# Will this change to a Trainium2 kernel pass its check?

The kernel runs 3 model parts in a row (nomic, lumina, bloom560) on the 8 cores of one Trainium2 chip. It is written with Tile and Bass and kept as a source tree under src/, which a build step joins into one file. The check builds it, runs it in the instruction-level simulator with the race detector on, and compares the outputs with a reference. The source before the change passes.

## The change

~~~diff
--- a/src/common/attention.py
+++ b/src/common/attention.py
@@ -1,6 +1,5 @@
 from typing import Any, Callable, NamedTuple
 from src.common.kinds import ACT, ALU, AX, BF, EXP_SET, F32, P
-LEAD = 1
 WARM = 4
 class Block(NamedTuple):
     q: Any
@@ -62,84 +61,88 @@
         slot, ps = self.next_st()
         for t in range(n):
             last = nc.tensor.matmul(ps[64:65, t * P : (t + 1) * P], low[:, t : t + 1], self.consts.ident, start=True, stop=True)
-        turned = self.free["low", i % 2] = pipe.mark("tensor", last)
+        self.turned = self.free["low", i % 2] = pipe.mark("tensor", last)
+        self.turned_at = slot
+    def copy_rows(self, b):
+        nc, pipe, slot = self.nc, self.pipe, self.turned_at
         engine = "vector" if self.single else "scalar"
         copy = nc.vector.tensor_copy if self.single else nc.scalar.copy
-        pipe.wait(engine, turned)
-        self.ready = self.free["st", slot] = pipe.mark(engine, copy(b.q[64:65, b.q0 : b.q0 + b.w], ps[64:65, : b.w]))
+        pipe.wait(engine, self.turned)
+        self.ready = self.free["st", slot] = pipe.mark(engine, copy(b.q[64:65, b.q0 : b.q0 + b.w], self.st[slot][64:65, : b.w]))
     def next_st(self):
         slot = self.n_st % 2
         self.n_st += 1
         self.pipe.wait("tensor", self.free.get(("st", slot)))
         return slot, self.st[slot]
-    def block(self, i, blocks, units):
-        nc, pipe, tiles, b = self.nc, self.pipe, self.nk // P, blocks[i]
-        mix, prob, slots = self.mix[i % 2], self.prob[i % 2], []
-        mine, later = units.get(i + 1, []), units.get(i + 2, [])
-        def scores(t):
-            slot, ps = self.next_st()
-            pipe.wait("tensor", self.ready)
-            one = nc.tensor.matmul(ps[:, : b.w], b.k[:, t * P : (t + 1) * P], b.q[:, b.q0 : b.q0 + b.w], start=True, stop=True)
-            slots.append((slot, pipe.mark("tensor", one)))
-        def take(these, n):
-            for _ in range(min(n, len(these))):
-                these.pop(0)()
-        def due(t):
-            n, steps = len(mine) + sum(taken), tiles - 2
-            return min(n, -(-(t + 1) * n // steps)) - sum(taken)
-        taken = []
-        scores(0)
-        scores(1)
-        for t in range(tiles):
-            slot, done = slots[t]
-            pipe.wait("scalar", done, self.free.get(("prob", i % 2)) if t == 0 else None)
-            made = pipe.mark("scalar", nc.scalar.activation(prob[:, t, : b.w], self.st[slot][:, : b.w], ACT.Exp, scale=self.scale))
-            self.free["st", slot] = made
-            if t == 1 and i:
-                self.inverse(i - 1, blocks[i - 1])
-            if t == 3 and i:
-                self.store(i - 1, blocks[i - 1])
-            if t == tiles - 1 and i + 1 < len(blocks):
-                self.rows(i + 1, blocks[i + 1])
-            if t + 2 < tiles:
-                scores(t + 2)
+    def scores_t(self, b, t):
+        slot, ps = self.next_st()
+        self.pipe.wait("tensor", self.ready)
+        one = self.nc.tensor.matmul(ps[:, : b.w], b.k[:, t * P : (t + 1) * P], b.q[:, b.q0 : b.q0 + b.w], start=True, stop=True)
+        self.waiting.append((slot, self.pipe.mark("tensor", one)))
+    def step(self, i, b, t, tiles):
+        nc, pipe, (slot, done) = self.nc, self.pipe, self.waiting.pop(0)
+        mix, prob = self.mix[i % 2], self.prob[i % 2]
+        pipe.wait("scalar", done, self.free.get(("prob", i % 2)) if t == 0 else None)
+        made = pipe.mark("scalar", nc.scalar.activation(prob[:, t, : b.w], self.st[slot][:, : b.w], ACT.Exp, scale=self.scale))
+        self.free["st", slot] = made
+        def add():
             pipe.wait("tensor", made, self.free.get(("mix", i % 2)) if t == 0 else None)
             last = nc.tensor.matmul(mix[:, : b.w], b.v(t), prob[:, t, : b.w], start=t == 0, stop=t == tiles - 1)
-            n = due(t)
-            take(mine, n)
-            taken.append(n)
-        self.free["prob", i % 2] = pipe.mark("tensor", last)
-        take(later, LEAD)
-    def inverse(self, i, b):
-        nc, pipe = self.nc, self.pipe
-        good, sums = halves(b.top)
+            if t == tiles - 1:
+                self.free["prob", i % 2] = pipe.mark("tensor", last)
+        return add
+    def end(self, i, b, part):
+        nc, pipe, (good, sums) = self.nc, self.pipe, halves(b.top)
         mix, inv = self.mix[i % 2], self.inv[i % 2]
-        pipe.wait("scalar", self.free["prob", i % 2], self.free.get(("inv", i % 2)))
-        pipe.wait("scalar", pipe.mark("scalar", nc.scalar.activation(inv[good, : b.w], mix[sums, : b.w], ACT.Ln)))
-        self.inverted = pipe.mark("scalar", nc.scalar.activation(inv[good, : b.w], inv[good, : b.w], ACT.Exp, scale=-1.0))
-    def store(self, i, b):
-        good, _ = halves(b.top)
-        self.pipe.wait("vector", self.inverted)
-        last = self.pipe.mark("vector", b.store(self.nc.vector, self.mix[i % 2][good, : b.w], self.inv[i % 2][good, : b.w]))
-        self.free["mix", i % 2] = self.free["inv", i % 2] = last
-        self.stored[id(b.home)] = (b.home, last)
+        if part == 0:
+            pipe.wait("scalar", self.free["prob", i % 2], self.free.get(("inv", i % 2)))
+            self.inverted = pipe.mark("scalar", nc.scalar.activation(inv[good, : b.w], mix[sums, : b.w], ACT.Ln))
+        elif part == 1:
+            pipe.wait("scalar", self.inverted)
+            self.inverted = pipe.mark("scalar", nc.scalar.activation(inv[good, : b.w], inv[good, : b.w], ACT.Exp, scale=-1.0))
+        else:
+            pipe.wait("vector", self.inverted)
+            last = pipe.mark("vector", b.store(nc.vector, mix[good, : b.w], inv[good, : b.w]))
+            self.free["mix", i % 2] = self.free["inv", i % 2] = last
+            self.stored[id(b.home)] = (b.home, last)
     def run(self, blocks, beside=()):
         self.nc.scalar.preload_act_table_set(EXP_SET)
         for _ in range(WARM):
             self.nc.tensor.matmul(self.mix[1][:], self.consts.ident, self.consts.low[:].rearrange("p m n -> p (m n)"), start=True, stop=True)
-        units = {i: self.score_units(i, b) for i, b in enumerate(blocks)}
-        first, beside = units.pop(0), list(beside)
+        tiles, turn_at, self.waiting = self.nk // P, self.nk // P // 2, []
+        first, beside = self.score_units(0, blocks[0]), list(beside)
         for n, unit in enumerate(first):
             unit()
             while len(beside) > (len(first) - 1 - n) // 2:
                 beside.pop(0)()
+        plan = []
+        for i in range(1, len(blocks)):
+            units = self.score_units(i, blocks[i])
+            last = tiles * (i - 1) + turn_at - 2
+            plan += [(last - (len(units) - 1 - n) * tiles // len(units), unit) for n, unit in enumerate(units)]
+        def take(g):
+            while plan and plan[0][0] <= g:
+                plan.pop(0)[1]()
         self.rows(0, blocks[0])
-        for _ in range(min(LEAD, len(units[1]))):
-            units[1].pop(0)()
-        for i in range(len(blocks)):
-            self.block(i, blocks, units)
-        self.inverse(i, blocks[i])
-        self.store(i, blocks[i])
+        self.copy_rows(blocks[0])
+        take(-1)
+        steps = [(i, b, t) for i, b in enumerate(blocks) for t in range(tiles)]
+        for _, b, t in steps[:2]:
+            self.scores_t(b, t)
+        for g, (i, b, t) in enumerate(steps):
+            add = self.step(i, b, t, tiles)
+            if i and t in (0, 2, 3):
+                self.end(i - 1, blocks[i - 1], (0, 2, 3).index(t))
+            if t == turn_at + 1 and i + 1 < len(blocks):
+                self.copy_rows(blocks[i + 1])
+            if g + 2 < len(steps):
+                self.scores_t(*steps[g + 2][1:])
+            add()
+            take(g)
+            if t == turn_at and i + 1 < len(blocks):
+                self.rows(i + 1, blocks[i + 1])
+        for part in range(3):
+            self.end(i, b, part)
 def bufs(make, tag, nk, chunk, first, last):
     out = [make(f"{tag}_prob{i}", nk // P * 1024, first, last) for i in range(2)]
     out += [make(f"{tag}_inv{i}", 2048, first, last) for i in range(2)]
--- a/src/common/rope.py
+++ b/src/common/rope.py
@@ -29,12 +29,13 @@
                 self.nc.tensor.transpose(ps[:, r, :], self.wide[i][:, r0 + r, :], self.consts.ident)
             (copy or self.nc.vector.tensor_copy)(home[:, :, r0 : r0 + step], ps[:].rearrange("q r p -> q p r"))
         return self.tables[i]
-def turn(nc, arena, consts_turn, tag, raw, cos, sin, n):
+def turn(nc, arena, consts, tag, raw, cos, sin, n):
     ps = arena.bank("turn", [P, n])
-    nc.tensor.matmul(ps[:], consts_turn, raw, start=True, stop=True)
     a = arena.tile(tag + "_ta", [P, 512], BF, bufs=2)
     b = arena.tile(tag + "_tb", [P, 512], BF, bufs=2)
     nc.vector.tensor_tensor(a[:, :n], raw, cos, ALU.mult)
-    nc.vector.tensor_tensor(b[:, :n], ps[:], sin, ALU.mult)
-    return a[:, :n], b[:, :n]
+    nc.vector.tensor_tensor(b[:, :n], raw, sin, ALU.mult)
+    nc.tensor.matmul(ps[:], consts.ident, a[:, :n], start=True, stop=False)
+    nc.tensor.matmul(ps[:], consts.turn_half, b[:, :n], start=False, stop=True)
+    return ps
 
--- a/src/nomic/inputs.py
+++ b/src/nomic/inputs.py
@@ -7,12 +7,12 @@
     tiles = []
     for t in range(0, TILES, 2):
         pair = arena.tile(f"n_x{t}", [P, 2, DIM], BF)
-        stream.load(pair, [(pair[:], src[:, t : t + 2, :])], "scalar" if t % 4 else "sync")
+        stream.load(pair, [(pair[:], src[:, t : t + 2, :])])
         tiles += [pair[:, 0, :], pair[:, 1, :]]
     return tiles
 def load_heads(arena, stream, ins, keys):
     tiles = [arena.tile(f"n_w{k}", [P, CHUNKS, 192], BF) for k in keys]
-    return [stream.load(w, [(w[:], ins[f"nomic_w_{k}"].rearrange("(p c) n -> p c n", p=P))], "scalar") for k, w in zip(keys, tiles)]
+    return [stream.load(w, [(w[:], ins[f"nomic_w_{k}"].rearrange("(p c) n -> p c n", p=P))]) for k, w in zip(keys, tiles)]
 def turn_x(nc, arena, consts, tiles, xt, t):
     ps = arena.bank("xt", [P, CHUNKS, P], BF)
     for c in range(CHUNKS):
@@ -30,7 +30,7 @@
     nc.gpsimd.dma_start(out=rest[:], in_=x[bass.ds(pid * REST, REST), :])
     return main, rest
 def load_tables(arena, stream, ins):
-    return rope.load_tables(arena, stream, "n", ins["nomic_cos"], ins["nomic_sin"], TOKENS, "scalar")
+    return rope.load_tables(arena, stream, "n", ins["nomic_cos"], ins["nomic_sin"], TOKENS)
 def load_columns(nc, arena, ins):
     return vectors.Columns(nc, arena, "n_vec", [(k, ins["nomic_" + k]) for k in ("g_a", "b_a")])
 def load_rows(nc, arena, ins):
--- a/src/nomic/qkv.py
+++ b/src/nomic/qkv.py
@@ -30,11 +30,10 @@
         nc, (n0, w) = self.nc, SPANS[n]
         span = slice(n0, n0 + w)
         raw = self.raw[which, n][:, :w]
-        a, b = rope.turn(nc, self.arena, self.consts.turn_half, "n", raw, self.cos[:, span], self.sin[:, span], w)
+        ps = rope.turn(nc, self.arena, self.consts, "n", raw, self.cos[:, span], self.sin[:, span], w)
         homes = [x[0:64, span] for x in self.k] if which else [self.q[0][0:64, span], self.both[64:128, span]]
         for h, home in enumerate(homes):
-            rows = slice(64 * h, 64 * h + 64)
-            nc.vector.tensor_tensor(home, a[rows], b[rows], ALU.add)
+            nc.scalar.copy(home, ps[64 * h : 64 * h + 64])
     def shared_half(self):
         nc, high = self.nc, slice(64, 128)
         for at, lo, hi, n in ((128, 256, 768, 512), (0, 0, 128, 128)):
@@ -61,20 +60,18 @@
         def pick():
             for i in range(2):
                 nc.vector.tensor_scalar(self.pick[:, i, :], self.consts.ident, self.consts.mask[:, i : i + 1], None, ALU.mult)
-        side = {0: (lambda: select(0),), 3: (lambda: select(1),), 4: (pick,), 5: (lambda: select(2),)}
+        side = {0: (lambda: select(0),), 1: (lambda: select(1), lambda: base.widen(0)), 2: (lambda: base.widen(1), lambda: select(2)), 5: (pick,)}
         units = [(which, n) for which in (0, 1) for n in range(len(SPANS))]
         for u in range(len(units) + 2):
             for step in side.get(u, ()):
                 step()
             if u < len(units):
                 self.project(*units[u])
-            if u == 0:
-                base.widen(0)
+            if u == 1:
                 self.cos = base.turn(0, "tab")
-            if u == 1:
-                base.widen(1)
+                self.consts.finish()
+            if u == 2:
                 self.sin = base.turn(1, "tab")
-                self.consts.finish()
             if u == len(units):
                 self.shared_half()
             if u >= 2:
~~~

## Review

Nothing has been read yet beyond the change to attention.py, rope.py, inputs.py and qkv.py. Which files make up src/, and where do they lie?

~~~text
$ wc -l src/*
     1 src/NAME
    16 src/banks.py
    74 src/bloom560/attend.py
    23 src/bloom560/cache.py
     6 src/bloom560/config.py
    58 src/bloom560/inputs.py
    45 src/bloom560/mlp.py
    42 src/bloom560/plan.py
   206 src/build.py
    47 src/common/arena.py
   147 src/common/attention.py
    43 src/common/consts.py
    15 src/common/exchange.py
    47 src/common/gather.py
    54 src/common/glu.py
    11 src/common/kinds.py
    61 src/common/norm.py
    11 src/common/partner.py
    26 src/common/pipe.py
    14 src/common/project.py
    39 src/common/rope.py
    48 src/common/stream.py
    19 src/common/transpose.py
    29 src/common/vectors.py
    14 src/lumina/ahead.py
    24 src/lumina/attend.py
    10 src/lumina/config.py
    44 src/lumina/fold.py
    42 src/lumina/mix.py
    22 src/lumina/mlp.py
    63 src/lumina/modulation.py
    11 src/lumina/normed.py
     8 src/lumina/output.py
    52 src/lumina/plan.py
   103 src/lumina/qkv.py
    31 src/lumina/tables.py
    32 src/lumina/weights.py
    17 src/main.py
    36 src/nomic/attend.py
    10 src/nomic/config.py
    37 src/nomic/inputs.py
    33 src/nomic/mix.py
    46 src/nomic/plan.py
    81 src/nomic/qkv.py
    47 src/nomic/rest.py
    22 src/nomic/weights.py
   171 src/schedule.py
  2038 total
~~~

The tree has 47 files, with src/common/attention.py at 147 lines. How does the unchanged Attention class set up its slots, its low buffers, score_units and rows?

~~~text
$ cat -n src/common/attention.py | sed -n '1,78p'
1	from typing import Any, Callable, NamedTuple
2	from src.common.kinds import ACT, ALU, AX, BF, EXP_SET, F32, P
3	LEAD = 1
4	WARM = 4
5	class Block(NamedTuple):
6	    q: Any
7	    k: Any
8	    v: Callable
9	    q0: int
10	    w: int
11	    top: bool
12	    store: Callable
13	    home: Any = None
14	def halves(top):
15	    low, high = slice(0, 64), slice(64, 128)
16	    return (low, high) if top else (high, low)
17	class Attention:
18	    def __init__(self, arena, pipe, consts, tag, nk, chunk, scale):
19	        self.nc, self.pipe, self.consts, self.nk, self.chunk, self.scale = arena.nc, pipe, consts, nk, chunk, scale
20	        self.score = [arena.bank(f"score{i}", [P, 1024]) for i in range(2)]
21	        self.st = [arena.bank(f"st{i}", [P, 512]) for i in range(2)]
22	        self.mix = [arena.bank(f"mix{i}", [P, 512]) for i in range(2)]
23	        self.prob = [arena.tile(f"{tag}_prob{i}", [P, nk // P, 512], BF) for i in range(2)]
24	        self.inv = [arena.tile(f"{tag}_inv{i}", [P, 512], F32) for i in range(2)]
25	        self.single = nk == chunk
26	        self.neg = None if self.single else arena.tile(tag + "_neg", [P, 2, nk // chunk, 4], F32)
27	        self.low = arena.tile(tag + "_low", [P, 2, 4], BF)
28	        self.free = {}
29	        self.n_score = self.n_st = 0
30	        self.stored = {}
31	    def tiles(self):
32	        all3 = ("tensor", "vector", "scalar")
33	        out = [(t, ("tensor", "vector")) for t in self.score] + [(t, ("tensor", "scalar")) for t in self.prob]
34	        out += [(t, all3) for t in self.st]
35	        out += [(t, all3) for t in self.mix] + [(t, ("vector", "scalar")) for t in self.inv]
36	        out += [] if self.single else [(self.neg, ("vector",))]
37	        return out + [(self.low, ("tensor", "vector")), (self.consts.low, ("tensor",))]
38	    def score_units(self, i, b):
39	        def unit(t, c):
40	            slot = self.n_score % 2
41	            self.n_score += 1
42	            ps = self.score[slot]
43	            self.pipe.wait("tensor", self.free.get(("score", slot)))
44	            for j in range(0, self.chunk, 512):
45	                n, k0 = min(512, self.chunk - j), c * self.chunk + j
46	                last = self.nc.tensor.matmul(
47	                    ps[:, j : j + n], b.q[:, b.q0 + t * P : b.q0 + (t + 1) * P], b.k[:, k0 : k0 + n], start=True, stop=True
48	                )
49	            self.pipe.wait("vector", self.pipe.mark("tensor", last), self.free.get(("low", i % 2)) if self.single else None)
50	            out = self.low[:, i % 2, t : t + 1] if self.single else self.neg[:, i % 2, c, t : t + 1]
51	            best = self.nc.vector.reduce_max(out, ps[:, : self.chunk], AX.X, negate=True)
52	            self.free["score", slot] = self.maxima = self.pipe.mark("vector", best)
53	        return [lambda t=t, c=c: unit(t, c) for c in range(self.nk // self.chunk) for t in range(b.w // P)]
54	    def rows(self, i, b):
55	        nc, pipe, n = self.nc, self.pipe, b.w // P
56	        low, made = self.low[:, i % 2, :n], self.maxima
57	        if not self.single:
58	            neg = self.neg[:, i % 2]
59	            pipe.wait("vector", made, self.free.get(("low", i % 2)))
60	            made = pipe.mark("vector", nc.vector.tensor_tensor(low, neg[:, 0, :n], neg[:, 1, :n], ALU.min))
61	        pipe.wait("tensor", made)
62	        slot, ps = self.next_st()
63	        for t in range(n):
64	            last = nc.tensor.matmul(ps[64:65, t * P : (t + 1) * P], low[:, t : t + 1], self.consts.ident, start=True, stop=True)
65	        turned = self.free["low", i % 2] = pipe.mark("tensor", last)
66	        engine = "vector" if self.single else "scalar"
67	        copy = nc.vector.tensor_copy if self.single else nc.scalar.copy
68	        pipe.wait(engine, turned)
69	        self.ready = self.free["st", slot] = pipe.mark(engine, copy(b.q[64:65, b.q0 : b.q0 + b.w], ps[64:65, : b.w]))
70	    def next_st(self):
71	        slot = self.n_st % 2
72	        self.n_st += 1
73	        self.pipe.wait("tensor", self.free.get(("st", slot)))
74	        return slot, self.st[slot]
75	    def block(self, i, blocks, units):
76	        nc, pipe, tiles, b = self.nc, self.pipe, self.nk // P, blocks[i]
77	        mix, prob, slots = self.mix[i % 2], self.prob[i % 2], []
78	        mine, later = units.get(i + 1, []), units.get(i + 2, [])
~~~

The class has 2 st banks rotated by next_st at lines 70 to 74, and rows takes one of them; a first hazard is an st bank reused before its exponential when rows moves to mid-block, since n_st advances while two scores wait. Further hazards: the turn bank, and the select, widen and finish order. How does the unchanged block order the exponentials, the scores and rows, so that the rotation by 2 held?

~~~text
$ cat -n src/common/attention.py | sed -n '75,147p'
75	    def block(self, i, blocks, units):
76	        nc, pipe, tiles, b = self.nc, self.pipe, self.nk // P, blocks[i]
77	        mix, prob, slots = self.mix[i % 2], self.prob[i % 2], []
78	        mine, later = units.get(i + 1, []), units.get(i + 2, [])
79	        def scores(t):
80	            slot, ps = self.next_st()
81	            pipe.wait("tensor", self.ready)
82	            one = nc.tensor.matmul(ps[:, : b.w], b.k[:, t * P : (t + 1) * P], b.q[:, b.q0 : b.q0 + b.w], start=True, stop=True)
83	            slots.append((slot, pipe.mark("tensor", one)))
84	        def take(these, n):
85	            for _ in range(min(n, len(these))):
86	                these.pop(0)()
87	        def due(t):
88	            n, steps = len(mine) + sum(taken), tiles - 2
89	            return min(n, -(-(t + 1) * n // steps)) - sum(taken)
90	        taken = []
91	        scores(0)
92	        scores(1)
93	        for t in range(tiles):
94	            slot, done = slots[t]
95	            pipe.wait("scalar", done, self.free.get(("prob", i % 2)) if t == 0 else None)
96	            made = pipe.mark("scalar", nc.scalar.activation(prob[:, t, : b.w], self.st[slot][:, : b.w], ACT.Exp, scale=self.scale))
97	            self.free["st", slot] = made
98	            if t == 1 and i:
99	                self.inverse(i - 1, blocks[i - 1])
100	            if t == 3 and i:
101	                self.store(i - 1, blocks[i - 1])
102	            if t == tiles - 1 and i + 1 < len(blocks):
103	                self.rows(i + 1, blocks[i + 1])
104	            if t + 2 < tiles:
105	                scores(t + 2)
106	            pipe.wait("tensor", made, self.free.get(("mix", i % 2)) if t == 0 else None)
107	            last = nc.tensor.matmul(mix[:, : b.w], b.v(t), prob[:, t, : b.w], start=t == 0, stop=t == tiles - 1)
108	            n = due(t)
109	            take(mine, n)
110	            taken.append(n)
111	        self.free["prob", i % 2] = pipe.mark("tensor", last)
112	        take(later, LEAD)
113	    def inverse(self, i, b):
114	        nc, pipe = self.nc, self.pipe
115	        good, sums = halves(b.top)
116	        mix, inv = self.mix[i % 2], self.inv[i % 2]
117	        pipe.wait("scalar", self.free["prob", i % 2], self.free.get(("inv", i % 2)))
118	        pipe.wait("scalar", pipe.mark("scalar", nc.scalar.activation(inv[good, : b.w], mix[sums, : b.w], ACT.Ln)))
119	        self.inverted = pipe.mark("scalar", nc.scalar.activation(inv[good, : b.w], inv[good, : b.w], ACT.Exp, scale=-1.0))
120	    def store(self, i, b):
121	        good, _ = halves(b.top)
122	        self.pipe.wait("vector", self.inverted)
123	        last = self.pipe.mark("vector", b.store(self.nc.vector, self.mix[i % 2][good, : b.w], self.inv[i % 2][good, : b.w]))
124	        self.free["mix", i % 2] = self.free["inv", i % 2] = last
125	        self.stored[id(b.home)] = (b.home, last)
126	    def run(self, blocks, beside=()):
127	        self.nc.scalar.preload_act_table_set(EXP_SET)
128	        for _ in range(WARM):
129	            self.nc.tensor.matmul(self.mix[1][:], self.consts.ident, self.consts.low[:].rearrange("p m n -> p (m n)"), start=True, stop=True)
130	        units = {i: self.score_units(i, b) for i, b in enumerate(blocks)}
131	        first, beside = units.pop(0), list(beside)
132	        for n, unit in enumerate(first):
133	            unit()
134	            while len(beside) > (len(first) - 1 - n) // 2:
135	                beside.pop(0)()
136	        self.rows(0, blocks[0])
137	        for _ in range(min(LEAD, len(units[1]))):
138	            units[1].pop(0)()
139	        for i in range(len(blocks)):
140	            self.block(i, blocks, units)
141	        self.inverse(i, blocks[i])
142	        self.store(i, blocks[i])
143	def bufs(make, tag, nk, chunk, first, last):
144	    out = [make(f"{tag}_prob{i}", nk // P * 1024, first, last) for i in range(2)]
145	    out += [make(f"{tag}_inv{i}", 2048, first, last) for i in range(2)]
146	    out += [] if nk == chunk else [make(tag + "_neg", 8 * (nk // chunk) * 4, first, last)]
147	    return out + [make(tag + "_low", 16, first, last)]
~~~

The open question is whether anything orders an st bank beyond its free entry. What do mark and wait do in pipe.py, and do they add an order of their own?

~~~text
$ cat -n src/common/pipe.py | sed -n '1,26p'
1	ENGINES = ("tensor", "vector", "scalar")
2	class Pipe:
3	    def __init__(self, tc, name):
4	        self.nc = tc.nc
5	        self.sems = {e: tc.alloc_semaphore(f"{name}_{e}") for e in ENGINES}
6	        self.begin()
7	    def begin(self):
8	        self.count = dict.fromkeys(ENGINES, 0)
9	        self.seen = {e: dict.fromkeys(ENGINES, 0) for e in ENGINES}
10	        self.done = {}
11	    def mark(self, engine, inst):
12	        inst.then_inc(self.sems[engine], 1)
13	        self.count[engine] += 1
14	        return engine, self.count[engine]
15	    def wait(self, engine, *marks):
16	        for mark in marks:
17	            if mark is not None and self.seen[engine][mark[0]] < mark[1]:
18	                getattr(self.nc, engine).wait_ge(self.sems[mark[0]], mark[1])
19	                self.seen[engine][mark[0]] = mark[1]
20	    def close(self, tiles, early=()):
21	        for engine in ENGINES:
22	            mine = [tile[:] for tile, engines in tiles if engine in engines]
23	            if self.count[engine]:
24	                self.done[(self.sems[engine], self.count[engine])] = mine
25	        for tile, (engine, count) in early:
26	            self.done.setdefault((self.sems[engine], count), []).append(tile[:])
~~~

Pipe.wait orders by one count per engine, skips counts already seen and adds no order of its own. A rows call mid-block takes the bank of the next unread score. Which tiles enter the critical section in nomic?

~~~text
$ cat -n src/nomic/attend.py | sed -n '1,36p'
1	from src.common import exchange
2	from src.common.attention import Attention, Block, halves
3	from src.common.kinds import ALU, BF, P
4	from src.nomic.config import BLOCK, KEY_CHUNK, MAIN, QUERY_BLOCKS, REST, SCALE, SHARED_BLOCKS, TILES, TOKENS
5	def _own_store(send, q0, w):
6	    n = REST if q0 < 256 else MAIN
7	    if q0 < 256:
8	        out = send[:, q0 // REST : (q0 + w) // REST, MAIN:BLOCK]
9	    else:
10	        out = send[:, (q0 - 256) // MAIN : (q0 - 256 + w) // MAIN, 0:MAIN]
11	    cut = lambda x: x.rearrange("p (s n) -> p s n", n=n)
12	    return lambda vector, mix, inv: vector.tensor_tensor(out, cut(mix), cut(inv), ALU.mult)
13	def _shared_store(send, q0, mask):
14	    n, cols = (REST, slice(MAIN, BLOCK)) if q0 == 0 else (MAIN, slice(0, MAIN))
15	    good, _ = halves(False)
16	    cut = lambda x: x.rearrange("p (s n) -> p s n", n=n)
17	    def store(vector, mix, inv):
18	        for half in range(2):
19	            out, keep = send[good, 4 * half : 4 * half + 4, cols], mask[good, half : half + 1]
20	            last = vector.scalar_tensor_tensor(out, cut(mix), keep, cut(inv), ALU.mult, ALU.mult)
21	        return last
22	    return store
23	def attend(nc, tc, arena, pipe, consts, heads):
24	    q, k, v = heads.q, heads.k, heads.v
25	    send = [arena.tile("n_send0", [64, 8, BLOCK], BF), arena.tile("n_send1", [P, 8, BLOCK], BF)]
26	    att = Attention(arena, pipe, consts, "n", TOKENS, KEY_CHUNK, SCALE)
27	    own = [Block(q[0], k[0], lambda t: v[:, t, 0, :], q0, w, True, _own_store(send[0], q0, w), send[0]) for q0, w in QUERY_BLOCKS]
28	    both = [Block(q[1], k[1], lambda t: v[:, t, 1, :], q0, w, False, _shared_store(send[1], q0, consts.mask), send[1]) for q0, w in SHARED_BLOCKS]
29	    pipe.begin()
30	    with tc.tile_critical(name="n_att", done=pipe.done):
31	        att.run(own + both, [lambda g=g: heads.values(att, g) for g in range(-(-TILES // 4))])
32	        pipe.close(att.tiles() + [(v, ("tensor", "scalar")), (consts.mask, ("vector",)), *[(x, ("tensor", "scalar")) for x in q],
33	                                  *[(x, ("tensor",)) for x in [*k, heads.xt, heads.sel]]], att.stored.values())
34	    recv = arena.tile("n_recv", [P, 8, BLOCK], BF)
35	    exchange.all_to_all(tc, [[(recv[0:64], send[0][:]), (recv[64:128], send[1][64:128])]], "R p S n -> S p R n")
36	    return recv
~~~

The change also touches the call of rope.turn in src/nomic/qkv.py. What order do select, widen, finish and the turn bank follow there before the change?

~~~text
$ cat -n src/nomic/qkv.py | sed -n '1,80p'
1	from src.common import project, rope
2	from src.common.kinds import ALU, BF, P
3	from src.nomic import inputs
4	from src.nomic.config import CHUNKS, HALF, TILES, TOKENS
5	SPANS = ((0, 512), (512, 512), (1024, 256))
6	class Heads:
7	    def __init__(self, nc, arena, consts):
8	        self.nc, self.arena, self.consts = nc, arena, consts
9	        self.xt = arena.tile("n_xt", [P, CHUNKS, TOKENS], BF)
10	        self.sel = arena.tile("n_wsel", [P, 3, CHUNKS, 128], BF)
11	        self.k = [arena.tile(f"n_k{i}", [P, TOKENS], BF) for i in range(2)]
12	        self.q = [arena.tile("n_q0", [P, TOKENS], BF), arena.tile("n_q1", [P, HALF], BF)]
13	        self.both = arena.tile("n_qall", [P, TOKENS], BF)
14	        for tile in self.q + self.k:
15	            nc.gpsimd.memset(tile[64:128, :], 0.0)
16	        for tile in self.k:
17	            nc.gpsimd.memset(tile[64:65, :], 1.0)
18	        self.v = arena.tile("n_v", [P, TILES, 2, 128], BF)
19	        nc.gpsimd.memset(self.v[:, :, 0, 64:128], 1.0)
20	        nc.gpsimd.memset(self.v[:, :, 1, 0:64], 1.0)
21	        self.pick = arena.tile("n_pick", [P, 2, P], BF)
22	        self.raw = {}
23	    def project(self, which, n):
24	        nc, (n0, w) = self.nc, SPANS[n]
25	        ps = self.arena.bank("qk", [P, w])
26	        project.accumulate(nc, ps[:], ((self.sel[:, which, c, :], self.xt[:, c, n0 : n0 + w]) for c in range(CHUNKS)))
27	        self.raw[which, n] = self.arena.tile("n_raw", [P, 512], BF, bufs=4)
28	        nc.scalar.copy(self.raw[which, n][:, :w], ps[:])
29	    def rotate(self, which, n):
30	        nc, (n0, w) = self.nc, SPANS[n]
31	        span = slice(n0, n0 + w)
32	        raw = self.raw[which, n][:, :w]
33	        a, b = rope.turn(nc, self.arena, self.consts.turn_half, "n", raw, self.cos[:, span], self.sin[:, span], w)
34	        homes = [x[0:64, span] for x in self.k] if which else [self.q[0][0:64, span], self.both[64:128, span]]
35	        for h, home in enumerate(homes):
36	            rows = slice(64 * h, 64 * h + 64)
37	            nc.vector.tensor_tensor(home, a[rows], b[rows], ALU.add)
38	    def shared_half(self):
39	        nc, high = self.nc, slice(64, 128)
40	        for at, lo, hi, n in ((128, 256, 768, 512), (0, 0, 128, 128)):
41	            ps = self.arena.bank("qk", [64, n])
42	            for i, first in enumerate((lo, hi)):
43	                nc.tensor.matmul(ps[:], self.pick[high, i, high], self.both[high, first : first + n], start=i == 0, stop=i == 1)
44	            nc.scalar.copy(self.q[1][0:64, at : at + n], ps[:])
45	    def values(self, att, g):
46	        nc, pipe, t0, slot = self.nc, att.pipe, 4 * g, g % 2
47	        n, ps = min(4, TILES - t0), att.mix[slot][:].rearrange("p (t n) -> p t n", n=P)
48	        pipe.wait("tensor", att.free.get(("mix", slot)))
49	        for t in range(n):
50	            tok = slice((t0 + t) * P, (t0 + t + 1) * P)
51	            last = project.accumulate(nc, ps[:, t, :], ((self.xt[:, c, tok], self.sel[:, 2, c, :]) for c in range(CHUNKS)))
52	        pipe.wait("scalar", pipe.mark("tensor", last))
53	        nc.scalar.copy(self.v[:, t0 : t0 + n, 0, 0:64], ps[:, :n, 0:64])
54	        att.free["mix", slot] = pipe.mark("scalar", nc.scalar.copy(self.v[:, t0 : t0 + n, 1, 64:128], ps[:, :n, 64:128]))
55	    def run(self, tiles, raw, tables):
56	        nc = self.nc
57	        for t in range(TILES):
58	            inputs.turn_x(nc, self.arena, self.consts, tiles, self.xt, t)
59	        select = lambda i: inputs.select_heads(nc, self.consts, raw, self.sel, i)
60	        base = rope.Tables(nc, self.arena, self.consts, "n", tables)
61	        def pick():
62	            for i in range(2):
63	                nc.vector.tensor_scalar(self.pick[:, i, :], self.consts.ident, self.consts.mask[:, i : i + 1], None, ALU.mult)
64	        side = {0: (lambda: select(0),), 3: (lambda: select(1),), 4: (pick,), 5: (lambda: select(2),)}
65	        units = [(which, n) for which in (0, 1) for n in range(len(SPANS))]
66	        for u in range(len(units) + 2):
67	            for step in side.get(u, ()):
68	                step()
69	            if u < len(units):
70	                self.project(*units[u])
71	            if u == 0:
72	                base.widen(0)
73	                self.cos = base.turn(0, "tab")
74	            if u == 1:
75	                base.widen(1)
76	                self.sin = base.turn(1, "tab")
77	                self.consts.finish()
78	            if u == len(units):
79	                self.shared_half()
80	            if u >= 2:
~~~

The hazard of constants used before they are ready stays open, as turn now takes consts.ident and consts.turn_half. What does finish build, and when is each constant loaded?

~~~text
$ cat -n src/common/consts.py | sed -n '1,43p'
1	import numpy as np
2	import concourse.bass as bass
3	from src.common.arena import Buf
4	from src.common.kinds import BF, F32, P
5	def _tables():
6	    eye = np.eye(P, dtype=np.float32)
7	    half = np.zeros((P, P), np.float32)
8	    pair = np.zeros((P, P), np.float32)
9	    heads = np.zeros((P, P), np.float32)
10	    for h in (0, 64):
11	        for i in range(32):
12	            half[h + 32 + i, h + i], half[h + i, h + 32 + i] = -1, 1
13	            pair[h + 2 * i + 1, h + 2 * i], pair[h + 2 * i, h + 2 * i + 1] = -1, 1
14	        heads[h : h + 64, h : h + 64] = 1 / 64
15	    return np.stack([eye, half, pair, heads], axis=1)
16	BUFS = [
17	    Buf("c_f32", 4 * P * 4, "n.in", "b.ffn"),
18	    Buf("c_bf", 4 * P * 2, "n.in", "b.ffn"),
19	    Buf("c_mask", 8, "n.in", "b.ffn"),
20	    Buf("c_ones_f", P * 4, "n.in", "b.ffn"),
21	    Buf("c_ones_b", P * 2, "n.in", "b.ffn"),
22	]
23	class Consts:
24	    def __init__(self, nc, arena):
25	        table = nc.inline_tensor(_tables(), name="const_mats")
26	        self.nc = nc
27	        mats = self.mats = arena.tile("c_f32", [P, 4, P], F32)
28	        low = self.low = arena.tile("c_bf", [P, 4, P], BF)
29	        nc.scalar.dma_start(out=mats[:, 0, :], in_=table[:, 0, :])
30	        nc.gpsimd.dma_start(out=mats[:, 1:, :], in_=table[:, 1:, :])
31	        nc.vector.tensor_copy(low[:, 0, :], mats[:, 0, :])
32	        self.ident_f = mats[:, 0, :]
33	        self.ident, self.turn_half, self.turn_pair, self.head_mean = (low[:, i, :] for i in range(4))
34	        masks = nc.inline_tensor(np.array([[1 - r % 2, r % 2] for r in range(8)], np.float32), name="const_mask")
35	        self.mask = arena.tile("c_mask", [P, 2], F32)
36	        self.pid = nc.gpsimd.partition_id()
37	        nc.gpsimd.dma_start(out=self.mask[:], in_=masks[bass.ds(self.pid, 1), :].squeeze(0).partition_broadcast(P))
38	        self.ones_f = arena.tile("c_ones_f", [P, P], F32)
39	        self.ones_b = arena.tile("c_ones_b", [P, P], BF)
40	        nc.vector.memset(self.ones_f[:], 1.0)
41	        nc.vector.memset(self.ones_b[:], 1.0)
42	    def finish(self):
43	        self.nc.vector.tensor_copy(self.low[:, 1:, :], self.mats[:, 1:, :])
~~~

Does arena.py let Tile track the turn bank, so that writes on the tensor engine wait for the scalar copies that now read it?

~~~text
$ cat -n src/common/arena.py | sed -n '1,47p'
1	import random
2	from typing import NamedTuple
3	from src.common.kinds import BANK, F32
4	class Buf(NamedTuple):
5	    name: str
6	    nbytes: int
7	    first: str
8	    last: str
9	class Banks(NamedTuple):
10	    first: int
11	    size: int
12	    slots: int
13	def _place(spans, key):
14	    placed, top = [], 0
15	    for name, size, lo, hi in sorted(spans, key=key):
16	        spot = 0
17	        for start, end in sorted((s, s + n) for _, s, n, l, h in placed if l <= hi and h >= lo):
18	            if start - spot >= size:
19	                break
20	            spot = max(spot, end)
21	        placed.append((name, spot, size, lo, hi))
22	        top = max(top, spot + size)
23	    return {name: spot for name, spot, *_ in placed}, top
24	def layout(bufs, stages, limit, tries=400):
25	    when = {s: i for i, s in enumerate(stages)}
26	    spans = [(b.name, -(-b.nbytes // 64) * 64, when[b.first], when[b.last]) for b in bufs]
27	    assert len({s[0] for s in spans}) == len(spans) and all(lo <= hi for _, _, lo, hi in spans)
28	    noise = random.Random(0)
29	    for n in range(tries):
30	        weight = {s[0]: 1 + (noise.random() * 2 if n else 0) for s in spans}
31	        at, top = _place(spans, lambda s: (-s[1] * (s[3] - s[2] + 1) ** (n % 3 / 2) * weight[s[0]], s))
32	        if top <= limit:
33	            return at
34	    raise AssertionError(f"the plan does not fit in {limit} bytes")
35	class Arena:
36	    def __init__(self, tc, sbuf, psum, bufs, banks, stages):
37	        self.tc, self.nc, self._sbuf, self._psum = tc, tc.nc, sbuf, psum
38	        self.at = layout(bufs, stages, tc.nc.sbuf_bytes_remaining - 1024)
39	        self.banks, self.untaken = banks, {b.name for b in bufs}
40	    def tile(self, name, shape, dtype, bufs=1):
41	        self.untaken.discard(name)
42	        return self._sbuf.tile(list(shape), dtype, name=name, tag=name, bufs=bufs, offset=self.at[name])
43	    def bank(self, name, shape, dtype=F32):
44	        first, size, slots = self.banks[name]
45	        return self._psum.tile(list(shape), dtype, name=name, tag=f"{name}_{size}", bufs=slots, offset=first * BANK)
46	    def check(self):
47	        assert not self.untaken, f"planned but not used: {sorted(self.untaken)}"
~~~

The turn bank is a tracked tile; Consts.finish runs at line 77 of src/nomic/qkv.py. With which TOKENS, KEY_CHUNK and QUERY_BLOCKS does attention run?

~~~text
$ grep -rnE 'TOKENS =|TOKENS,|KEY_CHUNK|QUERY_BLOCKS|SHARED_BLOCKS|^P\b|P, |TILES =|REST =' src/nomic/config.py
1:TOKENS, DIM, HIDDEN = 1280, 768, 3072
2:CHUNKS, TILES, HID_TILES = DIM // 128, TOKENS // 128, HIDDEN // 128
4:MAIN, REST = 128, 32
7:QUERY_BLOCKS = ((256, 512), (768, 512), (0, 256))
9:SHARED_BLOCKS = ((128, 512), (0, 128))
10:KEY_CHUNK = 640
~~~

The turn bank and helper might have another caller that keeps the old signature, since lumina has rotary tables too. Which lines of src/ name rope, turn( or bank turn?

~~~text
$ grep -rnE 'import.*rope|import.*turn|[^_]turn\(|"turn"|turn_pair|_ta"|_tb"' src
src/bloom560/inputs.py:52:        self.vecs = self.columns.turn(consts, "b_vec")
src/bloom560/cache.py:16:    def turn(self, nc, consts, half, bank):
src/schedule.py:73:        n_cols, l_vecs = n_cols.turn(consts), l_vecs.turn(consts)
src/schedule.py:126:        cache.turn(nc, consts, 0, "kt")
src/schedule.py:146:        turn_keys = lambda: cache.turn(nc, consts, 1, "kt2")
src/banks.py:5:    "xt": Banks(0, 1, 4), "tab": Banks(6, 1, 2), "qk": Banks(2, 1, 2), "turn": Banks(4, 1, 2), "vec": Banks(6, 1, 1), "mod": Banks(7, 1, 1),
src/banks.py:6:    **{f"{key}{i}": Banks(at, 1, 1) for key, places in (("ms", (0, 1)), ("qk", (2, 3, 6, 7)), ("turn", (4, 5)))
src/common/consts.py:33:        self.ident, self.turn_half, self.turn_pair, self.head_mean = (low[:, i, :] for i in range(4))
src/common/rope.py:23:    def turn(self, i, bank="vec", copy=None):
src/common/rope.py:32:def turn(nc, arena, consts_turn, tag, raw, cos, sin, n):
src/common/rope.py:33:    ps = arena.bank("turn", [P, n])
src/common/rope.py:35:    a = arena.tile(tag + "_ta", [P, 512], BF, bufs=2)
src/common/rope.py:36:    b = arena.tile(tag + "_tb", [P, 512], BF, bufs=2)
src/common/vectors.py:18:    def turn(self, consts, bank="vec"):
src/nomic/inputs.py:2:from src.common import project, rope, vectors
src/nomic/qkv.py:1:from src.common import project, rope
src/nomic/qkv.py:33:        a, b = rope.turn(nc, self.arena, self.consts.turn_half, "n", raw, self.cos[:, span], self.sin[:, span], w)
src/nomic/qkv.py:73:                self.cos = base.turn(0, "tab")
src/nomic/qkv.py:76:                self.sin = base.turn(1, "tab")
src/lumina/tables.py:1:from src.common import rope
src/lumina/tables.py:18:        nc.tensor.matmul(ps[:], self.consts.turn_pair, cols[:], start=True, stop=True)
src/lumina/tables.py:30:        steps += [self.swapped] + [lambda i=i: self.base.turn(i) for i in range(2)] + [lambda i=i: self.scale(i) for i in range(3)]
src/lumina/qkv.py:26:        self.ms, self.turn = ([arena.bank(f"{key}{i}", [P, 512]) for i in range(2)] for key in ("ms", "turn"))
src/lumina/qkv.py:70:        self.marks["turned", u] = pipe.mark("tensor", nc.tensor.matmul(self.turn[i][:], self.consts.turn_pair, self.nrm[i][:], start=True, stop=True))
~~~

rope.turn has one caller, line 33 of src/nomic/qkv.py, which the change updates. Nomic has 1280 tokens, so 10 tiles and turn_at 5. The first rows call mid-block writes the bank of the next score before its exponential. Does the race detector follow PSUM too?

~~~text
$ grep -rnE '(race|Race).*(PSUM|psum|detect|semaphore|happens)|(PSUM|psum).*race' docs
(library or docs, not printed)
~~~

The detector treats unordered accesses of two engines to one PSUM bank and quadrant as a conflict. No later line was read that orders the st banks in another way. Does the check stop on the unread score bank in the nomic attention?

## Verdict

1. The change moves rows(i + 1) from the last tile, where no scores follow, to turn_at in mid-block; copy_rows follows one step later.
2. next_st (attention.py 70-74) alternates two banks and waits for free["st", slot]. Before, block called rows at its last tile, when the exponentials (line 96) of the last scores in both banks had been emitted.
3. Nomic has 1280 / 128 = 10 tiles, so turn_at is 5. At g = 5 the exponential of tile 5 frees its bank and scores of tile 7 take it. The other bank holds scores of tile 6, unread. rows then gets that bank; its free entry is the exponential of tile 4.
4. Line 64 writes row 64 there from the tensor engine, while the scalar exponential of tile 6 is still to come. Its wait covers the score matmul, and nothing orders it with the row matmul. Pipe.wait adds nothing. The next scores (tile 8) take the bank of unread tile 7 likewise.
5. rope.turn has one caller, which is updated. Its bank is a Tile tile, so the scalar reads are tracked; finish precedes the first rotate at u = 2; pick at u = 5 precedes shared_half at u = 6.
6. Marks precede their waits in emission, so a hang is unlikely; the unordered bank access weighs most.

Forecast: data race.

## The check

~~~text
tile_stack_nomic_lumina_bloom560.py: 45 modules, 1879 lines
E   concourse.bass_interp.WorkerRaceCondition: Worker process crashed during simulation: 1 (exit code 1), 2 (exit code 1), 3 (exit code 1), 4 (exit code 1), 5 (exit code 1), 6 (exit code 1), 7 (exit code 1), 8 (exit code 1)
E   Worker 1 raised bass_rust.PsumBankConflict: PSUM bank conflict (core 0): PE WRITE(st1_522) and the earlier Activation READ(st1_522) both use PSUM bank 5, partitions 64-95, and nothing orders them: the earlier instruction is Activation instruction #45 and engine PE is only synchronized with Activation instructions through #44. Two engines may not access one 2048-byte PSUM bank within the same 32-partition quadrant at the same time, reads included and whether or not their bytes overlap (here partitions 0-127 on Activation and 64-64 on PE): the bank is one single-ported RAM per partition and the hardware does not arbitrate. On trn2 the NEFF runs to completion and NRT reports TRAINIUM_NC_ERROR_TYPE_PSUM_COLLISION (NRT_EXEC_COMPLETED_WITH_ERR, code 1004), a colliding read can return corrupted data and a colliding Activation or DVE write is mostly dropped; measured for every pairing of a PE write, an Activation read or write and a DVE read or write in one block, clean across quadrants and across banks. Order the two with a semaphore wait, or put them on different banks. (neuron-cc's sc
E   Prior Instruction I-734 : ACT Activation wait:S[att_tensor]>=27 out=[dt.bfloat16@n_prob0_525_set+3072:[[5120, 128], [1, 512]]] in=[dt.float32@st1_522_set:[[512, 128], [1, 512]], 0, 0.125, 0] func=ActivationFunctionType.Exp  update:S[att_scalar]++1 layer=timed_kernel/n_att
E   Current Instruction I-729 :  PE Matmult wait:S[att_vector]>=18 out=[dt.float32@st1_522_set+32768:[[512, 1], [1, 128]]] in=[dt.bfloat16@c_bf_103_set:[[512, 128], [1, 128]], dt.bfloat16@n_low_530_set+4:[[8, 128], [1, 1]]] start_tensor_calc=True stop_tensor_calc=True tile_size=(128, 32) tile_position=(0, 64)  layer=timed_kernel/n_att
E   Prior READ AP: PhysicalAccessPattern(ap=[[512, 128], [1, 512]], offset=0, dtype=dt.float32, dynamic_ap_info=None, memref='st1_522', memsetref='st1_522_set', shape_register=None, bass_ap=None)
E   Current WRITE AP: PhysicalAccessPattern(ap=[[512, 1], [1, 128]], offset=32768, dtype=dt.float32, dynamic_ap_info=None, memref='st1_522', memsetref='st1_522_set', shape_register=None, bass_ap=None)
E   Prior Instruction Traceback:
E     File "test_sim_stack_nomic_lumina_bloom560.py", line 1161, in test_tile_stack_nomic_lumina_bloom560
E       _rtest()
E     File "test_sim_stack_nomic_lumina_bloom560.py", line 867, in test_tile_stack_nomic_lumina_bloom560
E       _ret = tile_stack_nomic_lumina_bloom560_kernel(tc, ins, outs)
E     File "src/main.py:17, in tile_stack_nomic_lumina_bloom560_kernel
E       schedule__run(tc, ins, outs)
E     File "src/schedule.py:49, in schedule__run
E       schedule___layers(nc, tc, arena, stream, consts, common_pipe__Pipe(tc, "att"), ins, outs, tiles)
E     File "src/schedule.py:71, in schedule___layers
E       recv = nomic_attend__attend(nc, tc, arena, pipe, consts, heads)
E     File "src/nomic/attend.py:31, in nomic_attend__attend
E       att.run(own + both, [lambda g=g: heads.values(att, g) for g in range(-(-nomic_config__TILES // 4))])
E     File "src/common/attention.py:133, in run
E       add = self.step(i, b, t, tiles)
E     File "src/common/attention.py:86, in step
E       made = pipe.mark("scalar", nc.scalar.activation(prob[:, t, : b.w], self.st[slot][:, : b.w], common_kinds__ACT.Exp, scale=self.scale))
E   Current Instruction Traceback:
E     File "test_sim_stack_nomic_lumina_bloom560.py", line 1161, in test_tile_stack_nomic_lumina_bloom560
E       _rtest()
E     File "test_sim_stack_nomic_lumina_bloom560.py", line 867, in test_tile_stack_nomic_lumina_bloom560
E       _ret = tile_stack_nomic_lumina_bloom560_kernel(tc, ins, outs)
E     File "src/main.py:17, in tile_stack_nomic_lumina_bloom560_kernel
E       schedule__run(tc, ins, outs)
E     File "src/schedule.py:49, in schedule__run
E       schedule___layers(nc, tc, arena, stream, consts, common_pipe__Pipe(tc, "att"), ins, outs, tiles)
E     File "src/schedule.py:71, in schedule___layers
E       recv = nomic_attend__attend(nc, tc, arena, pipe, consts, heads)
E     File "src/nomic/attend.py:31, in nomic_attend__attend
E       att.run(own + both, [lambda g=g: heads.values(att, g) for g in range(-(-nomic_config__TILES // 4))])
E     File "src/common/attention.py:143, in run
E       self.rows(i + 1, blocks[i + 1])
E     File "src/common/attention.py:63, in rows
E       last = nc.tensor.matmul(ps[64:65, t * common_kinds__P : (t + 1) * common_kinds__P], low[:, t : t + 1], self.consts.ident, start=True, stop=True)
E   (The other workers' errors are in this exception's `raised`, and on stderr.)
1 failed
~~~

## Finding the cause

The conflict is on st1, bank 5: the row matmul of line 63 writes it against the exponential of line 86, with PE ordered only through Activation #44 while that reader is #45. Can the row matmul use a score bank instead, and do all its takers wait on a free entry?

~~~text
$ cat -n src/common/attention.py | sed -n '28,105p'
28	        self.n_score = self.n_st = 0
29	        self.stored = {}
30	    def tiles(self):
31	        all3 = ("tensor", "vector", "scalar")
32	        out = [(t, ("tensor", "vector")) for t in self.score] + [(t, ("tensor", "scalar")) for t in self.prob]
33	        out += [(t, all3) for t in self.st]
34	        out += [(t, all3) for t in self.mix] + [(t, ("vector", "scalar")) for t in self.inv]
35	        out += [] if self.single else [(self.neg, ("vector",))]
36	        return out + [(self.low, ("tensor", "vector")), (self.consts.low, ("tensor",))]
37	    def score_units(self, i, b):
38	        def unit(t, c):
39	            slot = self.n_score % 2
40	            self.n_score += 1
41	            ps = self.score[slot]
42	            self.pipe.wait("tensor", self.free.get(("score", slot)))
43	            for j in range(0, self.chunk, 512):
44	                n, k0 = min(512, self.chunk - j), c * self.chunk + j
45	                last = self.nc.tensor.matmul(
46	                    ps[:, j : j + n], b.q[:, b.q0 + t * P : b.q0 + (t + 1) * P], b.k[:, k0 : k0 + n], start=True, stop=True
47	                )
48	            self.pipe.wait("vector", self.pipe.mark("tensor", last), self.free.get(("low", i % 2)) if self.single else None)
49	            out = self.low[:, i % 2, t : t + 1] if self.single else self.neg[:, i % 2, c, t : t + 1]
50	            best = self.nc.vector.reduce_max(out, ps[:, : self.chunk], AX.X, negate=True)
51	            self.free["score", slot] = self.maxima = self.pipe.mark("vector", best)
52	        return [lambda t=t, c=c: unit(t, c) for c in range(self.nk // self.chunk) for t in range(b.w // P)]
53	    def rows(self, i, b):
54	        nc, pipe, n = self.nc, self.pipe, b.w // P
55	        low, made = self.low[:, i % 2, :n], self.maxima
56	        if not self.single:
57	            neg = self.neg[:, i % 2]
58	            pipe.wait("vector", made, self.free.get(("low", i % 2)))
59	            made = pipe.mark("vector", nc.vector.tensor_tensor(low, neg[:, 0, :n], neg[:, 1, :n], ALU.min))
60	        pipe.wait("tensor", made)
61	        slot, ps = self.next_st()
62	        for t in range(n):
63	            last = nc.tensor.matmul(ps[64:65, t * P : (t + 1) * P], low[:, t : t + 1], self.consts.ident, start=True, stop=True)
64	        self.turned = self.free["low", i % 2] = pipe.mark("tensor", last)
65	        self.turned_at = slot
66	    def copy_rows(self, b):
67	        nc, pipe, slot = self.nc, self.pipe, self.turned_at
68	        engine = "vector" if self.single else "scalar"
69	        copy = nc.vector.tensor_copy if self.single else nc.scalar.copy
70	        pipe.wait(engine, self.turned)
71	        self.ready = self.free["st", slot] = pipe.mark(engine, copy(b.q[64:65, b.q0 : b.q0 + b.w], self.st[slot][64:65, : b.w]))
72	    def next_st(self):
73	        slot = self.n_st % 2
74	        self.n_st += 1
75	        self.pipe.wait("tensor", self.free.get(("st", slot)))
76	        return slot, self.st[slot]
77	    def scores_t(self, b, t):
78	        slot, ps = self.next_st()
79	        self.pipe.wait("tensor", self.ready)
80	        one = self.nc.tensor.matmul(ps[:, : b.w], b.k[:, t * P : (t + 1) * P], b.q[:, b.q0 : b.q0 + b.w], start=True, stop=True)
81	        self.waiting.append((slot, self.pipe.mark("tensor", one)))
82	    def step(self, i, b, t, tiles):
83	        nc, pipe, (slot, done) = self.nc, self.pipe, self.waiting.pop(0)
84	        mix, prob = self.mix[i % 2], self.prob[i % 2]
85	        pipe.wait("scalar", done, self.free.get(("prob", i % 2)) if t == 0 else None)
86	        made = pipe.mark("scalar", nc.scalar.activation(prob[:, t, : b.w], self.st[slot][:, : b.w], ACT.Exp, scale=self.scale))
87	        self.free["st", slot] = made
88	        def add():
89	            pipe.wait("tensor", made, self.free.get(("mix", i % 2)) if t == 0 else None)
90	            last = nc.tensor.matmul(mix[:, : b.w], b.v(t), prob[:, t, : b.w], start=t == 0, stop=t == tiles - 1)
91	            if t == tiles - 1:
92	                self.free["prob", i % 2] = pipe.mark("tensor", last)
93	        return add
94	    def end(self, i, b, part):
95	        nc, pipe, (good, sums) = self.nc, self.pipe, halves(b.top)
96	        mix, inv = self.mix[i % 2], self.inv[i % 2]
97	        if part == 0:
98	            pipe.wait("scalar", self.free["prob", i % 2], self.free.get(("inv", i % 2)))
99	            self.inverted = pipe.mark("scalar", nc.scalar.activation(inv[good, : b.w], mix[sums, : b.w], ACT.Ln))
100	        elif part == 1:
101	            pipe.wait("scalar", self.inverted)
102	            self.inverted = pipe.mark("scalar", nc.scalar.activation(inv[good, : b.w], inv[good, : b.w], ACT.Exp, scale=-1.0))
103	        else:
104	            pipe.wait("vector", self.inverted)
105	            last = pipe.mark("vector", b.store(nc.vector, mix[good, : b.w], inv[good, : b.w]))
~~~

In what order does run emit the score units, rows, copy_rows and scores, so that a score bank would be free between rows and copy_rows?

~~~text
$ cat -n src/common/attention.py | sed -n '106,150p'
106	            self.free["mix", i % 2] = self.free["inv", i % 2] = last
107	            self.stored[id(b.home)] = (b.home, last)
108	    def run(self, blocks, beside=()):
109	        self.nc.scalar.preload_act_table_set(EXP_SET)
110	        for _ in range(WARM):
111	            self.nc.tensor.matmul(self.mix[1][:], self.consts.ident, self.consts.low[:].rearrange("p m n -> p (m n)"), start=True, stop=True)
112	        tiles, turn_at, self.waiting = self.nk // P, self.nk // P // 2, []
113	        first, beside = self.score_units(0, blocks[0]), list(beside)
114	        for n, unit in enumerate(first):
115	            unit()
116	            while len(beside) > (len(first) - 1 - n) // 2:
117	                beside.pop(0)()
118	        plan = []
119	        for i in range(1, len(blocks)):
120	            units = self.score_units(i, blocks[i])
121	            last = tiles * (i - 1) + turn_at - 2
122	            plan += [(last - (len(units) - 1 - n) * tiles // len(units), unit) for n, unit in enumerate(units)]
123	        def take(g):
124	            while plan and plan[0][0] <= g:
125	                plan.pop(0)[1]()
126	        self.rows(0, blocks[0])
127	        self.copy_rows(blocks[0])
128	        take(-1)
129	        steps = [(i, b, t) for i, b in enumerate(blocks) for t in range(tiles)]
130	        for _, b, t in steps[:2]:
131	            self.scores_t(b, t)
132	        for g, (i, b, t) in enumerate(steps):
133	            add = self.step(i, b, t, tiles)
134	            if i and t in (0, 2, 3):
135	                self.end(i - 1, blocks[i - 1], (0, 2, 3).index(t))
136	            if t == turn_at + 1 and i + 1 < len(blocks):
137	                self.copy_rows(blocks[i + 1])
138	            if g + 2 < len(steps):
139	                self.scores_t(*steps[g + 2][1:])
140	            add()
141	            take(g)
142	            if t == turn_at and i + 1 < len(blocks):
143	                self.rows(i + 1, blocks[i + 1])
144	        for part in range(3):
145	            self.end(i, b, part)
146	def bufs(make, tag, nk, chunk, first, last):
147	    out = [make(f"{tag}_prob{i}", nk // P * 1024, first, last) for i in range(2)]
148	    out += [make(f"{tag}_inv{i}", 2048, first, last) for i in range(2)]
149	    out += [] if nk == chunk else [make(tag + "_neg", 8 * (nk // chunk) * 4, first, last)]
150	    return out + [make(tag + "_low", 16, first, last)]
~~~

Every taker in the class waits on a free entry: score units on line 42, and the units run between rows and copy_rows number none. Does the row turn run without conflict in a score bank, with its free entry set by the copy?

The message names a PE write of st1, bank 5, at row 64 (rows, line 63) against the Activation read of the same bank (step, line 86), PE being ordered with Activation only through #44 while the reader is #45. Since the change, rows (lines 142-143) runs at turn_at, after scores_t of g + 2 has taken the bank that step g freed. Two scores then wait unread in the two st banks. next_st on line 61 hands rows the bank of scores g + 1, whose free entry is the exponential of g - 1; the exponential of g + 1 comes later. The next scores_t likewise takes the bank of g + 2. The cure lets rows use the alternating score banks, whose units wait for their free entry, and leaves st to the scores.

~~~diff
--- a/src/common/attention.py
+++ b/src/common/attention.py
@@ -29,7 +29,7 @@
         self.stored = {}
     def tiles(self):
         all3 = ("tensor", "vector", "scalar")
-        out = [(t, ("tensor", "vector")) for t in self.score] + [(t, ("tensor", "scalar")) for t in self.prob]
+        out = [(t, all3) for t in self.score] + [(t, ("tensor", "scalar")) for t in self.prob]
         out += [(t, all3) for t in self.st]
         out += [(t, all3) for t in self.mix] + [(t, ("vector", "scalar")) for t in self.inv]
         out += [] if self.single else [(self.neg, ("vector",))]
@@ -57,8 +57,10 @@
             neg = self.neg[:, i % 2]
             pipe.wait("vector", made, self.free.get(("low", i % 2)))
             made = pipe.mark("vector", nc.vector.tensor_tensor(low, neg[:, 0, :n], neg[:, 1, :n], ALU.min))
-        pipe.wait("tensor", made)
-        slot, ps = self.next_st()
+        slot = self.n_score % 2
+        self.n_score += 1
+        ps = self.score[slot]
+        pipe.wait("tensor", made, self.free.get(("score", slot)))
         for t in range(n):
             last = nc.tensor.matmul(ps[64:65, t * P : (t + 1) * P], low[:, t : t + 1], self.consts.ident, start=True, stop=True)
         self.turned = self.free["low", i % 2] = pipe.mark("tensor", last)
@@ -68,7 +70,7 @@
         engine = "vector" if self.single else "scalar"
         copy = nc.vector.tensor_copy if self.single else nc.scalar.copy
         pipe.wait(engine, self.turned)
-        self.ready = self.free["st", slot] = pipe.mark(engine, copy(b.q[64:65, b.q0 : b.q0 + b.w], self.st[slot][64:65, : b.w]))
+        self.ready = self.free["score", slot] = pipe.mark(engine, copy(b.q[64:65, b.q0 : b.q0 + b.w], self.score[slot][64:65, : b.w]))
     def next_st(self):
         slot = self.n_st % 2
         self.n_st += 1
~~~

The bank conflict should go: the exponential of step g alone frees the st bank that scores of g + 2 take, and a score unit waits for the row copy. The early row turn, the split inverse and the rope change stay. The check likely passes.

~~~text
tile_stack_nomic_lumina_bloom560.py: 45 modules, 1881 lines
Relative error of output 0 in the simulator: 3.917e-03
Relative error of output 1 in the simulator: 4.542e-03
Relative error of output 2 in the simulator: 5.939e-03
1 passed
~~~

The fix was run again with one part left out at a time (lines of the changed kernel):
- src/common/attention.py:32: not needed, the check passes without it.
- src/common/attention.py:60: needed; without it: E   concourse.bass_interp.WorkerRaceCondition: Worker process crashed during simulation: 1 (exit code 1), 2 (exit code 1), 3 (exit code 1), 4 (exit code 1), 5 (exit code 1), 6 (exit code 1), 7 (exit c
- src/common/attention.py:71: needed; without it: E   concourse.bass_interp.WorkerFailure: Worker process crashed during simulation: 1 (exit code 1), 2 (exit code 1), 3 (exit code 1), 4 (exit code 1), 5 (exit code 1), 6 (exit code 1), 7 (exit code 1)

What is left of the fix, which passes:

~~~diff
--- a/src/common/attention.py
+++ b/src/common/attention.py
@@ -57,8 +57,10 @@
             neg = self.neg[:, i % 2]
             pipe.wait("vector", made, self.free.get(("low", i % 2)))
             made = pipe.mark("vector", nc.vector.tensor_tensor(low, neg[:, 0, :n], neg[:, 1, :n], ALU.min))
-        pipe.wait("tensor", made)
-        slot, ps = self.next_st()
+        slot = self.n_score % 2
+        self.n_score += 1
+        ps = self.score[slot]
+        pipe.wait("tensor", made, self.free.get(("score", slot)))
         for t in range(n):
             last = nc.tensor.matmul(ps[64:65, t * P : (t + 1) * P], low[:, t : t + 1], self.consts.ident, start=True, stop=True)
         self.turned = self.free["low", i % 2] = pipe.mark("tensor", last)
@@ -68,7 +70,7 @@
         engine = "vector" if self.single else "scalar"
         copy = nc.vector.tensor_copy if self.single else nc.scalar.copy
         pipe.wait(engine, self.turned)
-        self.ready = self.free["st", slot] = pipe.mark(engine, copy(b.q[64:65, b.q0 : b.q0 + b.w], self.st[slot][64:65, : b.w]))
+        self.ready = self.free["score", slot] = pipe.mark(engine, copy(b.q[64:65, b.q0 : b.q0 + b.w], self.score[slot][64:65, : b.w]))
     def next_st(self):
         slot = self.n_st % 2
         self.n_st += 1
~~~

## Why

In src/common/attention.py the change moves rows from a block's last tile to turn_at, after scores_t of step g + 2. Two scores then wait unread in st0 and st1, and next_st hands rows the bank of step g + 1, whose free entry names the exponential of g - 1. The first run bears this out with PsumBankConflict on st1: the row matmul's write was ordered with Activation only through #44, while the exponential into n_prob0+3072 (tile 6, at 512 columns per tile) was #45. With the row turn and its copy in a score bank the check passed. No run isolates the next scores_t, which takes the bank of g + 2. In these versions the row turn failed in a bank whose scores had no exponential emitted yet, and held where its bank held no unread scores and the copy read that same bank.

Read before the verdict: src/common/attention.py:1-78, src/common/attention.py:75-147, src/common/pipe.py:1-26, src/nomic/attend.py:1-36, src/nomic/qkv.py:1-80, src/common/consts.py:1-43, src/common/arena.py:1-47.
